# Will this change to a Trainium2 kernel pass its check?

The kernel runs 3 model parts in a row (bertb, ebf, cerebras) on the 8 cores of one Trainium2 chip. It is written with Tile and Bass and kept as a source tree under src/, which a build step joins into one file. The check builds it, runs it in the instruction-level simulator with the race detector on, and compares the outputs with a reference. The source before the change passes.

## The change

~~~diff
--- a/src/bertb/config.py
+++ b/src/bertb/config.py
@@ -4,7 +4,7 @@
 A_TOKENS, B_TOKENS = 512, 768
 A, B = 64, 96
 GROUP = {"A": 4, "B": 6}
-PARTS = (("A", 384, 2), ("B", 0, 3))
+PARTS = (("B", 0, 3), ("A", 384, 2))
 SHARD = ("core_a", "core_b")
 def shard_spec():
     by_head = (None, SHARD)
--- a/src/bertb/ffn.py
+++ b/src/bertb/ffn.py
@@ -5,23 +5,22 @@
 from src.common.types import AF, P
 from src.common.views import tile_of
 M = FF // P
-def up(ctx):
+OWN = {"A": A, "B": B}
+def up(ctx, part):
     nc, mem = ctx.nc, ctx.mem
-    cols, ring = ctx.share["b.cols"], Ring(mem, range(8))
+    cols, ring = ctx.share["b.cols"], Ring(mem, (2, 3, 6, 7))
     for m in range(M):
-        ps = ring.next(P, A + B)
-        accumulate(nc, ps[:], ((tile_of(mem["b.wup"][:, k, :], m, M), mem["b.x1T"][:, k, :]) for k in range(KT)))
-        last = nc.scalar.activation(mem["b.hid"][:, m, :], ps[:], AF.Gelu_apprx_tanh, bias=cols.col("up", m), scale=1.0)
-    return last
+        ps = ring.next(P, OWN[part])
+        accumulate(nc, ps[:], ((tile_of(mem["b.wup"][:, k, :], m, M), mem[f"b.x1T{part}"][:, k, :]) for k in range(KT)))
+        nc.scalar.activation(mem[f"b.hid{part}"][:, m, :], ps[:], AF.Gelu_apprx_tanh, bias=cols.col("up", m), scale=1.0)
 def down(ctx, part):
-    nc, mem = ctx.nc, ctx.mem
-    first, n = (0, B) if part == "B" else (B, A)
+    nc, mem, n = ctx.nc, ctx.mem, OWN[part]
     r, small = mem[f"b.r{part}"], mem[f"b.small{part}"]
-    ps = mem.bank(0 if part == "B" else 2, (n, D))
+    ps = mem.bank(0, (n, D))
     for a, size in chunks(D, 512):
-        terms = [(mem["b.hid"][:, k, first : first + n], mem["b.wdown"][:, k, a : a + size]) for k in range(M)]
+        terms = [(mem[f"b.hid{part}"][:, k, :], mem["b.wdown"][:, k, a : a + size]) for k in range(M)]
         accumulate(nc, ps[:, a : a + size], [*terms, (ctx.consts.ones[0:1, :n], mem["b.rows"][:, 1, a : a + size])])
     evac.add(nc, r[:], ps[:], r[:])
-    norms.stats(ctx, r[:], small)
+    norms.stats(ctx, r[:], small, "pool")
     norms.apply(ctx, r[:], small, (mem[f"b.y{part}"][:],), mem["b.gm"], mem["b.bm"], r[:])
 
--- a/src/bertb/plan.py
+++ b/src/bertb/plan.py
@@ -21,8 +21,6 @@
         Buf("b.wo", (8, D), "b.in", "b.mix"),
         Buf("b.wup", (KT, FF), "b.in", "b.up"),
         Buf("b.wdown", (FF // 128, D), "b.in", "b.down"),
-        Buf("b.hid", (FF // 128, A + B), "b.up", "b.down"),
-        Buf("b.x1T", (KT, A + B), "b.mix", "b.up"),
         *(Buf(f"b.{n}", (D,), "b.in", "b.mix", parts=B) for n in ("ga", "ba")),
         *(Buf(f"b.{n}", (D,), "b.in", "b.down", parts=B) for n in ("gm", "bm")),
     ]
@@ -33,6 +31,8 @@
             Buf(f"b.own{part}", (D,), "b.in", "b.mix", parts=own),
             Buf(f"b.r{part}", (D,), "b.mix", "b.down", F32, parts=own),
             Buf(f"b.h{part}", (D,), "b.mix", "b.up", parts=own),
+            Buf(f"b.x1T{part}", (KT, own), "b.mix", "b.up"),
+            Buf(f"b.hid{part}", (FF // 128, own), "b.up", "b.down"),
             Buf(f"b.y{part}", (D,), "b.down", "e.merge", parts=own),
             Buf(f"b.small{part}", (16,), "b.mix", "b.down", F32, parts=own),
         ]
--- a/src/bertb/proj.py
+++ b/src/bertb/proj.py
@@ -10,7 +10,7 @@
     nc, mem = ctx.nc, ctx.mem
     n = B if part == "B" else A
     got, own, r, h, small = (mem[f"b.{k}{part}"] for k in ("got", "own", "r", "h", "small"))
-    ps = mem.bank(0 if part == "A" else 2, (n, D))
+    ps = mem.bank(0, (n, D))
     for a, size in chunks(D, 512):
         terms = [(ctx.consts.ones[0:1, :n], mem["b.rows"][:, 0, a : a + size])]
         for slot, parts in ((0, P), (1, 64)):
@@ -18,9 +18,8 @@
             terms += [(mine[g], mem["b.wo"][:parts, slot * 4 + g, a : a + size]) for g in range(4)]
         last = accumulate(nc, ps[:, a : a + size], terms)
     evac.add(nc, r[:], ps[:], own[:])
-    norms.stats(ctx, r[:], small)
+    norms.stats(ctx, r[:], small, "act" if part == "B" else "pool")
     norms.apply(ctx, r[:], small, (h[:], r[:]), mem["b.ga"], mem["b.ba"], r[:])
-    first = 0 if part == "B" else B
-    to_features(ctx, Ring(mem, (4 if part == "A" else 5,)), h[:], mem["b.x1T"][:, :, first : first + n], "act")
+    to_features(ctx, Ring(mem, (4 if part == "A" else 5,)), h[:], mem[f"b.x1T{part}"][:], "act")
     return last
 
--- a/src/bertb/qkv.py
+++ b/src/bertb/qkv.py
@@ -34,7 +34,7 @@
                 out = mem["b.kT"][base : base + 64, 2 * slot + base // 64, start : start + n]
                 evac.add_bias(ctx.nc, "act", out, ps[base : base + 64], cols.col(f"k{slot}", 0, 64, base))
     own = HALF * (ctx.pid % 2)
-    for start, n in ((384, 256), (0, 384)):
+    for start, n in ((0, 384), (384, 256)):
         for slot, parts in ((0, P), (1, 64)):
             ps = _project(ctx, acc, "q", slot, parts, xT[:, :, bass.ds(own + start, n)])
             for base in range(0, parts, 64):
--- a/src/common/consts.py
+++ b/src/common/consts.py
@@ -2,7 +2,7 @@
 from src.common.types import ALU, EPS, F32, P
 def buffers(first, last):
     return [Buf("k.ident", (P,), first, last), Buf("k.ones", (P,), first, last),
-            Buf("k.eps", (1,), first, last, F32), Buf("k.zeros", (4,), first, last)]
+            Buf("k.power", (1,), first, last, F32), Buf("k.eps", (1,), first, last, F32), Buf("k.zeros", (4,), first, last)]
 class Consts:
     def __init__(self, ctx):
         nc, mem = ctx.nc, ctx.mem
@@ -10,7 +10,8 @@
         nc.gpsimd.memset(self.ident[:], 0.0)
         nc.gpsimd.affine_select(out=self.ident[:], in_=self.ident[:], compare_op=ALU.not_equal, fill=1.0, base=0, pattern=[[-1, P]], channel_multiplier=1)
         nc.vector.memset(self.ones[:], 1.0)
-        self.eps, self.zeros = mem["k.eps"], mem["k.zeros"]
+        self.eps, self.zeros, self.power = mem["k.eps"], mem["k.zeros"], mem["k.power"]
+        nc.vector.memset(self.power[:], -0.5)
         nc.vector.memset(self.eps[:], EPS)
         nc.vector.memset(self.zeros[:], 0.0)
 
--- a/src/common/norms.py
+++ b/src/common/norms.py
@@ -1,7 +1,7 @@
 from src.common.order import follow
 from src.common.types import AF, ALU
 CHUNK = 384
-def stats(ctx, x, small):
+def stats(ctx, x, small, root="act"):
     nc, n = ctx.nc, x.shape[0]
     width = x.shape[1]
     pieces = -(-width // CHUNK)
@@ -9,9 +9,13 @@
     for c in range(pieces):
         nc.vector.bn_stats(out=raw[:, c, :], in_=x[:, c * CHUNK : min(width, (c + 1) * CHUNK)])
     nc.vector.bn_aggr(out=small[:n, 0:2], in_=raw)
-    inverse_root(ctx, small[:n, 1:2])
-def inverse_root(ctx, var):
+    inverse_root(ctx, small[:n, 1:2], root)
+def inverse_root(ctx, var, root="act"):
     nc, n = ctx.nc, var.shape[0]
+    if root == "pool":
+        nc.gpsimd.tensor_tensor(out=var, in0=var, in1=ctx.consts.eps[:n, :], op=ALU.add)
+        nc.gpsimd.tensor_tensor(out=var, in0=var, in1=ctx.consts.power[:n, :], op=ALU.pow)
+        return
     nc.scalar.activation(var, var, AF.Ln, bias=ctx.consts.eps[:n, :], scale=1.0)
     nc.scalar.activation(var, var, AF.Exp, scale=-0.5)
 def tables(ctx, after=None):
--- a/src/ebf/consts.py
+++ b/src/ebf/consts.py
@@ -6,6 +6,9 @@
     nc.gpsimd.affine_select(out=flip[:], in_=flip[:], compare_op=ALU.not_equal, fill=1.0, base=1 - TILE, pattern=[[1, TILE]], channel_multiplier=1)
     nc.gpsimd.memset(mask[:], 0.0)
     nc.gpsimd.memset(mask[:, HALO : HALO + T], 1.0)
+def edges_of_gathered(ctx):
+    ctx.nc.gpsimd.memset(ctx.mem["e.xh"][:, 0], 0.0)
+    ctx.nc.gpsimd.memset(ctx.mem["e.xh"][:, 9], 0.0)
 def diagonals(ctx):
     nc, cols, diag = ctx.nc, ctx.share["t.cols"], ctx.mem["e.diag"]
     for i in range(cols.n):
--- a/src/ebf/norm.py
+++ b/src/ebf/norm.py
@@ -10,9 +10,7 @@
 def gather(ctx, y):
     nc, mem = ctx.nc, ctx.mem
     small, xn, xnT, xh = mem["e.small"], mem["e.xn"], mem["e.xnT"], mem["e.xh"]
-    nc.gpsimd.memset(xh[:, 0], 0.0)
-    nc.gpsimd.memset(xh[:, 9], 0.0)
-    norms.stats(ctx, y[:], small)
+    norms.stats(ctx, y[:], small, "pool")
     norms.center(ctx, y[:], small, xn[:])
     to_features(ctx, Ring(mem, (4,)), xn[:], xnT[:].rearrange("p k (u m) -> p k u m", m=GROUP), "dve", true_order)
     exchange.all_gather(ctx, xh[:, 1:9], xnT[:], "R p k t -> S p R k t")
--- a/src/ebf/plan.py
+++ b/src/ebf/plan.py
@@ -8,8 +8,8 @@
         Buf("e.raw", (112,), "b.in", "b.mix"),
         Buf("e.cols", (112,), "b.in", "e.down", F32),
         Buf("t.raw", (120,), "b.in", "b.mix"),
-        Buf("t.cols", (120,), "b.in", "b.up", F32),
-        Buf("e.diag", ((TAPS + MERGE_TAPS) * m, 128), "b.up", "e.merge"),
+        Buf("t.cols", (120,), "b.in", "e.in", F32),
+        Buf("e.diag", ((TAPS + MERGE_TAPS) * m, 128), "e.x", "e.merge"),
         Buf("e.flip", (TILE,), "b.in", "e.att"),
         Buf("e.mask", (WIN + 8 * OWN,), "b.in", "e.merge"),
         Buf("e.bias", (HEADS, TILES, T), "b.mix", "e.att", parts=TILE),
@@ -25,7 +25,7 @@
         Buf("e.wmdown", (MUP // 128, D), "e.qkv", "e.down"),
         Buf("e.xn", (D,), "b.down", "e.x", parts=OWN),
         Buf("e.xnT", (KT, OWN), "b.down", "e.in"),
-        Buf("e.xh", (10, KT, OWN), "b.down", "e.in"),
+        Buf("e.xh", (10, KT, OWN), "b.mix", "e.in"),
         Buf("e.edge", (KT, 8), "e.x", "e.x"),
         Buf("e.ha", (KT, T), "e.x", "e.att"),
         Buf("e.hq", (KT, 8 * Q), "e.x", "e.qkv"),
--- a/src/schedule.py
+++ b/src/schedule.py
@@ -33,20 +33,23 @@
     stage(ctx)
     b_att.run(ctx)
     stage(ctx)
-    for part in "AB":
+    for part in "BA":
         b_proj.send(ctx, part)
     for name in ("e.cols", "t.cols", "c.cols"):
         ctx.share[name].convert(ctx)
     e_consts.early(ctx)
-    b_proj.run(ctx, "A")
+    e_consts.edges_of_gathered(ctx)
+    stage(ctx)
     landed = b_proj.run(ctx, "B")
     e_loads.w_in(ctx, 0, landed)
     e_loads.attention(ctx, landed)
-    norms.tables(ctx, b_ffn.up(ctx))
-    e_consts.diagonals(ctx)
+    b_ffn.up(ctx, "B")
+    b_proj.run(ctx, "A")
+    b_ffn.down(ctx, "B")
+    stage(ctx)
+    e_norm.gather(ctx, ctx.mem["b.yB"])
     e_loads.output(ctx, None)
-    b_ffn.down(ctx, "B")
-    e_norm.gather(ctx, ctx.mem["b.yB"])
+    b_ffn.up(ctx, "A")
     b_ffn.down(ctx, "A")
     stage(ctx)
 def ebf(ctx):
@@ -55,6 +58,7 @@
     e_qkv.prepare(ctx)
     e_loads.merge(ctx, landed)
     e_norm.all_tokens(ctx)
+    e_consts.diagonals(ctx)
     e_local.expand(ctx, 1)
     e_local.center(ctx)
     last = e_local.expand(ctx, 0)
~~~

## Review

The change reorders the parts in src/schedule.py and splits b.hid and b.x1T. What order do the stages and calls have in src/schedule.py before the change?

~~~text
$ cat -n src/schedule.py | sed -n '1,80p'
1	from contextlib import ExitStack
2	from src.bertb import attention as b_att, ffn as b_ffn, loads as b_loads, output as b_out, plan as b_plan, proj as b_proj, qkv as b_qkv
3	from src.cerebras import attention as c_att, ffn as c_ffn, loads as c_loads, norm as c_norm, pick as c_pick, plan as c_plan, proj as c_proj, qkv as c_qkv
4	from src.common import consts, norms
5	from src.common.arena import Arena
6	from src.common.context import Ctx
7	from src.common.order import stage
8	from src.common.stream import Stream
9	from src.ebf import attention as e_att, consts as e_consts, ffn as e_ffn, loads as e_loads, local as e_local, merge as e_merge, norm as e_norm, plan as e_plan, qkv as e_qkv
10	STAGES = (*b_plan.STAGES, *e_plan.STAGES, *c_plan.STAGES)
11	def buffers():
12	    return [*consts.buffers(STAGES[0], STAGES[-1]), *b_plan.buffers(), *e_plan.buffers(), *c_plan.buffers()]
13	def run(tc, ins, outs):
14	    with ExitStack() as stack:
15	        mem = Arena(tc, stack, buffers(), STAGES)
16	        ctx = Ctx(tc, {k: v[:] for k, v in ins.items()}, [o[:] for o in outs], mem, tc.nc.partition_id())
17	        ctx.stream = Stream(ctx)
18	        ctx.consts = consts.Consts(ctx)
19	        bert(ctx)
20	        ebf(ctx)
21	        cerebras(ctx)
22	def bert(ctx):
23	    b_loads.first(ctx)
24	    b_qkv.prepare(ctx)
25	    b_loads.second(ctx)
26	    e_loads.vectors(ctx)
27	    c_loads.vectors(ctx)
28	    b_loads.third(ctx)
29	    ctx.share["b.cols"].convert(ctx, "act")
30	    norms.tables(ctx)
31	    b_qkv.run(ctx)
32	    e_loads.w_in(ctx, 1)
33	    stage(ctx)
34	    b_att.run(ctx)
35	    stage(ctx)
36	    for part in "AB":
37	        b_proj.send(ctx, part)
38	    for name in ("e.cols", "t.cols", "c.cols"):
39	        ctx.share[name].convert(ctx)
40	    e_consts.early(ctx)
41	    b_proj.run(ctx, "A")
42	    landed = b_proj.run(ctx, "B")
43	    e_loads.w_in(ctx, 0, landed)
44	    e_loads.attention(ctx, landed)
45	    norms.tables(ctx, b_ffn.up(ctx))
46	    e_consts.diagonals(ctx)
47	    e_loads.output(ctx, None)
48	    b_ffn.down(ctx, "B")
49	    e_norm.gather(ctx, ctx.mem["b.yB"])
50	    b_ffn.down(ctx, "A")
51	    stage(ctx)
52	def ebf(ctx):
53	    e_norm.own_window(ctx)
54	    landed = e_norm.edges(ctx)
55	    e_qkv.prepare(ctx)
56	    e_loads.merge(ctx, landed)
57	    e_norm.all_tokens(ctx)
58	    e_local.expand(ctx, 1)
59	    e_local.center(ctx)
60	    last = e_local.expand(ctx, 0)
61	    for part in "BA":
62	        b_out.send(ctx, part, landed)
63	    e_loads.ffn(ctx, last)
64	    norms.tables(ctx, last)
65	    e_local.normalize(ctx)
66	    e_qkv.run(ctx)
67	    for part in "BA":
68	        b_out.store(ctx, part)
69	    stage(ctx)
70	    e_att.run(ctx)
71	    stage(ctx)
72	    e_att.send(ctx)
73	    e_local.convolve(ctx)
74	    e_local.project(ctx)
75	    landed = e_merge.attention_output(ctx)
76	    c_loads.first(ctx, landed)
77	    c_loads.second(ctx, landed)
78	    c_att.mask(ctx)
79	    c_pick.make(ctx)
80	    e_merge.run(ctx, ctx.mem["b.yB"])
~~~

src/schedule.py lines 36 to 51 gave the old order: both b_proj runs before one b_ffn.up, then diagonals. How does src/common/arena.py place buffers by stage and hand out PSUM banks?

~~~text
$ cat -n src/common/arena.py | sed -n '1,73p'
1	from dataclasses import dataclass
2	from random import Random
3	from src.common.types import BF16, F32, P, size_of
4	SBUF_BYTES = 212_800
5	BANK_BYTES = 2048
6	TRIES = 400
7	BANKS = 8
8	@dataclass(frozen=True)
9	class Buf:
10	    name: str
11	    free: tuple
12	    first: str
13	    last: str
14	    dtype: object = BF16
15	    parts: int = P
16	    @property
17	    def nbytes(self):
18	        n = size_of(self.dtype)
19	        for f in self.free:
20	            n *= f
21	        return -(-n // 32) * 32
22	def assign(bufs, stages):
23	    at = {s: i for i, s in enumerate(stages)}
24	    spans = {b.name: (at[b.first], at[b.last]) for b in bufs}
25	    assert len(spans) == len(bufs) and all(a <= b for a, b in spans.values())
26	    order, dice, worst = sorted(bufs, key=lambda b: (-b.nbytes, b.name)), Random(1), None
27	    for _ in range(TRIES):
28	        offsets, worst = _place(order, spans)
29	        if worst is None:
30	            return offsets
31	        order.remove(worst)
32	        order.insert(dice.randrange(max(1, len(order) // 2)), worst)
33	    raise AssertionError(f"arena: {worst.name} ({worst.nbytes} B) does not fit in {worst.first}..{worst.last}")
34	def _place(order, spans):
35	    placed, offsets = [], {}
36	    for b in order:
37	        first, last = spans[b.name]
38	        spot = 0
39	        for low, high, a, z in sorted(placed):
40	            if a <= last and first <= z:
41	                if spot + b.nbytes <= low:
42	                    break
43	                spot = max(spot, high)
44	        if spot + b.nbytes > SBUF_BYTES:
45	            return None, b
46	        placed.append((spot, spot + b.nbytes, first, last))
47	        offsets[b.name] = spot
48	    return offsets, None
49	class Arena:
50	    def __init__(self, tc, stack, bufs, stages):
51	        self.offsets = assign(bufs, stages)
52	        self.bufs = {b.name: b for b in bufs}
53	        self.sbuf = stack.enter_context(tc.sbuf_pool(name="arena", bufs=1))
54	        self.psum = stack.enter_context(tc.psum_pool(name="banks", bufs=1))
55	        self.tiles, self.count = {}, 0
56	    def __getitem__(self, name):
57	        if name not in self.tiles:
58	            b = self.bufs[name]
59	            self.tiles[name] = self.sbuf.tile([b.parts, *b.free], b.dtype, name=name.replace(".", "_"), offset=self.offsets[name])
60	        return self.tiles[name]
61	    def fresh(self, name):
62	        self.tiles.pop(name, None)
63	        return self[name]
64	    def bank(self, first, shape, dtype=F32):
65	        self.count += 1
66	        return self.psum.tile(list(shape), dtype, name=f"bank{first}_{self.count}", offset=first * BANK_BYTES)
67	class Ring:
68	    def __init__(self, arena, slots):
69	        self.arena, self.slots, self.turn = arena, list(slots), 0
70	    def next(self, *shape, dtype=F32):
71	        slot = self.slots[self.turn % len(self.slots)]
72	        self.turn += 1
73	        return self.arena.fresh(slot) if isinstance(slot, str) else self.arena.bank(slot, shape, dtype)
~~~

src/common/arena.py lines 34 to 48 place by first fit over stage spans alone. Which buffers does src/ebf/plan.py declare, with which first and last stages?

~~~text
$ cat -n src/ebf/plan.py | sed -n '1,58p'
1	from src.common.arena import Buf
2	from src.common.types import F32
3	from src.ebf.config import D, GATE, HEADS, KT, MERGE_TAPS, MUP, OWN, PAIR, Q, T, TAPS, TILE, TILES, WIN
4	STAGES = ("e.x", "e.in", "e.qkv", "e.att", "e.conv", "e.mix", "e.merge", "e.up", "e.down")
5	def buffers():
6	    m = GATE // 128
7	    out = [
8	        Buf("e.raw", (112,), "b.in", "b.mix"),
9	        Buf("e.cols", (112,), "b.in", "e.down", F32),
10	        Buf("t.raw", (120,), "b.in", "b.mix"),
11	        Buf("t.cols", (120,), "b.in", "b.up", F32),
12	        Buf("e.diag", ((TAPS + MERGE_TAPS) * m, 128), "b.up", "e.merge"),
13	        Buf("e.flip", (TILE,), "b.in", "e.att"),
14	        Buf("e.mask", (WIN + 8 * OWN,), "b.in", "e.merge"),
15	        Buf("e.bias", (HEADS, TILES, T), "b.mix", "e.att", parts=TILE),
16	        *(Buf(f"e.w{n}", (KT, HEADS * 64), "b.mix", "e.att") for n in "qkv"),
17	        Buf("e.rows", (2, D), "b.in", "e.down", parts=1),
18	        Buf("e.bv", (HEADS * 64,), "b.in", "e.att"),
19	        Buf("e.win1", (KT, GATE), "b.att", "e.in"),
20	        Buf("e.win0", (KT, GATE), "b.mix", "e.in"),
21	        Buf("e.wo", (8, D), "e.x", "e.mix"),
22	        Buf("e.wout", (m, D), "b.down", "e.conv"),
23	        Buf("e.wmerge", (m, D), "e.x", "e.merge"),
24	        Buf("e.wmup", (KT, MUP), "e.qkv", "e.up"),
25	        Buf("e.wmdown", (MUP // 128, D), "e.qkv", "e.down"),
26	        Buf("e.xn", (D,), "b.down", "e.x", parts=OWN),
27	        Buf("e.xnT", (KT, OWN), "b.down", "e.in"),
28	        Buf("e.xh", (10, KT, OWN), "b.down", "e.in"),
29	        Buf("e.edge", (KT, 8), "e.x", "e.x"),
30	        Buf("e.ha", (KT, T), "e.x", "e.att"),
31	        Buf("e.hq", (KT, 8 * Q), "e.x", "e.qkv"),
32	        Buf("e.hg", (KT, WIN), "e.x", "e.in"),
33	        Buf("e.both", (2 * m, WIN), "e.in", "e.conv"),
34	        Buf("e.kT", (2, T), "e.qkv", "e.att"),
35	        Buf("e.qT", (HEADS, 8 * Q), "e.qkv", "e.att"),
36	        Buf("e.v", (T // 128, HEADS, 128), "e.qkv", "e.att"),
37	        *(Buf(f"e.p{i}", (T,), "e.att", "e.att", parts=TILE) for i in range(4)),
38	        *(Buf(f"e.pT{i}", (T // 128, 8 * Q), "e.att", "e.att") for i in range(2)),
39	        Buf("e.peak", (4,), "e.att", "e.att", F32),
40	        *(Buf(f"e.{n}", (8 * Q,), "e.att", "e.att", F32, parts=64) for n in ("log", "inv")),
41	        Buf("e.mix", (8, 2, Q), "e.att", "e.merge"),
42	        Buf("e.got", (8, 2, Q), "e.att", "e.mix"),
43	        Buf("e.cen", (m, WIN), "e.in", "e.conv"),
44	        Buf("e.sq", (m, WIN), "e.in", "e.qkv"),
45	        Buf("e.rstd", (WIN,), "e.qkv", "e.qkv"),
46	        Buf("e.var", (WIN,), "e.qkv", "e.qkv", F32),
47	        Buf("e.z", (m, PAIR), "e.conv", "e.conv"),
48	        Buf("e.pair", (2 * KT, PAIR), "e.conv", "e.merge"),
49	        Buf("e.sum", (2 * KT, OWN), "e.merge", "e.merge"),
50	        Buf("e.hid", (MUP // 128, OWN), "e.up", "e.down"),
51	        Buf("e.hT", (KT, OWN), "e.merge", "e.up"),
52	        Buf("e.h", (D,), "e.merge", "e.up", parts=OWN),
53	        Buf("e.r", (D,), "e.merge", "e.down", F32, parts=OWN),
54	        Buf("e.t", (D,), "e.merge", "e.merge", F32, parts=OWN),
55	        Buf("e.y", (2, D), "e.down", "c.up", parts=OWN),
56	        Buf("e.small", (16,), "b.down", "e.down", F32, parts=OWN),
57	    ]
58	    return out + [Buf(f"e.{n}", (D,), "e.x", "e.merge", parts=OWN) for n in ("gm", "bm")]
~~~

src/ebf/plan.py gave its spans. Which buffers and stages does src/bertb/plan.py declare?

~~~text
$ cat -n src/bertb/plan.py | sed -n '1,39p'
1	from src.bertb.config import A, A_TOKENS, B, B_TOKENS, D, FF, GROUP, HEADS, KT, T
2	from src.common.arena import Buf
3	from src.common.types import F32
4	STAGES = ("b.in", "b.qkv", "b.att", "b.mix", "b.up", "b.down")
5	def buffers():
6	    out = [
7	        *(Buf(f"b.x{part}{half}", (m // 2, D), "b.in", "b.qkv") for half in range(2) for part, m in GROUP.items()),
8	        Buf("b.xT", (KT, T), "b.in", "b.att"),
9	        *(Buf(f"b.w{n}", (KT, HEADS * 64), "b.in", "b.att") for n in "qkv"),
10	        Buf("b.bv", (HEADS * 64,), "b.in", "b.att"),
11	        Buf("b.raw", (32,), "b.in", "b.qkv"),
12	        Buf("b.cols", (32,), "b.in", "b.up", F32),
13	        Buf("b.rows", (2, D), "b.in", "b.down", parts=1),
14	        Buf("b.kT", (HEADS, T), "b.qkv", "b.att"),
15	        Buf("b.qT", (HEADS, T // 2), "b.qkv", "b.att"),
16	        Buf("b.v", (T // 128, HEADS, 128), "b.qkv", "b.att"),
17	        *(Buf(f"b.pT{i}", (T // 128, 384), "b.att", "b.att") for i in range(2)),
18	        Buf("b.part", (2, 3, 3), "b.att", "b.att", F32),
19	        Buf("b.top", (2, 3), "b.att", "b.att"),
20	        *(Buf(f"b.{n}", (384,), "b.att", "b.att", F32, parts=64) for n in ("log", "inv")),
21	        Buf("b.wo", (8, D), "b.in", "b.mix"),
22	        Buf("b.wup", (KT, FF), "b.in", "b.up"),
23	        Buf("b.wdown", (FF // 128, D), "b.in", "b.down"),
24	        Buf("b.hid", (FF // 128, A + B), "b.up", "b.down"),
25	        Buf("b.x1T", (KT, A + B), "b.mix", "b.up"),
26	        *(Buf(f"b.{n}", (D,), "b.in", "b.mix", parts=B) for n in ("ga", "ba")),
27	        *(Buf(f"b.{n}", (D,), "b.in", "b.down", parts=B) for n in ("gm", "bm")),
28	    ]
29	    for part, tokens, own in (("A", A_TOKENS, A), ("B", B_TOKENS, B)):
30	        out += [
31	            Buf(f"b.mix{part}", (8, 2, own // 2), "b.att", "b.mix"),
32	            Buf(f"b.got{part}", (2, 8, own // 2), "b.att", "b.mix"),
33	            Buf(f"b.own{part}", (D,), "b.in", "b.mix", parts=own),
34	            Buf(f"b.r{part}", (D,), "b.mix", "b.down", F32, parts=own),
35	            Buf(f"b.h{part}", (D,), "b.mix", "b.up", parts=own),
36	            Buf(f"b.y{part}", (D,), "b.down", "e.merge", parts=own),
37	            Buf(f"b.small{part}", (16,), "b.mix", "b.down", F32, parts=own),
38	        ]
39	    return out
~~~

src/ebf/plan.py and src/bertb/plan.py gave the spans. In the new order up for B starts b.hidB before proj A reads b.wo (last stage b.mix). What do stage and follow do in src/common/order.py?

~~~text
$ cat -n src/common/order.py | sed -n '1,8p'
1	from concourse import mybir
2	def depend(ctx, later, earlier, sync):
3	    kind = mybir.DependencyClass.Sync if sync else mybir.DependencyClass.NoSync
4	    ctx.tc.add_manual_dep(later, earlier.name, mybir.DependencyInfo(kind, mybir.DependencyReason.DATA), reason="order of the queues and links")
5	def follow(ctx, later, earlier, sync=True):
6	    depend(ctx, later.ins, earlier.ins, sync)
7	def stage(ctx):
8	    ctx.tc.no_sync_barrier()
~~~

Which buffers and stages does src/cerebras/plan.py add to the arena?

~~~text
$ cat -n src/cerebras/plan.py | sed -n '1,41p'
1	from src.cerebras.config import COLS, D, HM, KH, KT, OWN, PACK, SLOTS, T, TILES
2	from src.common.arena import Buf
3	from src.common.types import F32
4	STAGES = ("c.x", "c.qkv", "c.att", "c.proj", "c.norm", "c.up", "c.down", "c.out")
5	def buffers():
6	    return [
7	        *(Buf(f"c.w{n}", (KT, 256), "e.conv", "c.qkv") for n in "qkv"),
8	        Buf("c.wup", (KT, HM * 128), "e.conv", "c.up"),
9	        Buf("c.wo", (KT, COLS), "e.mix", "c.proj"),
10	        Buf("c.wdown", (HM, D), "e.mix", "c.down"),
11	        Buf("c.raw", (64,), "b.in", "b.mix"),
12	        Buf("c.cols", (64,), "b.in", "c.up", F32),
13	        Buf("c.bv", (256,), "e.mix", "c.qkv"),
14	        Buf("c.rows", (2, COLS), "b.in", "c.out", parts=1),
15	        Buf("c.mask", (384,), "e.mix", "c.att"),
16	        Buf("c.xn", (768,), "e.down", "c.x", parts=OWN),
17	        Buf("c.xnT", (KH, OWN), "e.down", "c.qkv"),
18	        Buf("c.xh", (8, KH, OWN), "e.down", "c.x"),
19	        Buf("c.hT", (KT, SLOTS * OWN), "c.x", "c.qkv"),
20	        Buf("c.kT", (2, T), "c.qkv", "c.att"),
21	        Buf("c.qT", (2, T), "c.qkv", "c.att"),
22	        Buf("c.v", (TILES, 2, 128), "c.qkv", "c.att"),
23	        *(Buf(f"c.p{i}", (T,), "c.att", "c.att") for i in range(3)),
24	        *(Buf(f"c.pT{i}", (TILES, 128), "c.att", "c.att") for i in range(3)),
25	        *(Buf(f"c.peak{i}", (3,), "c.att", "c.att", F32) for i in range(3)),
26	        Buf("c.mix", (3, 128), "c.att", "c.norm"),
27	        Buf("c.got", (8, 3, 128), "c.att", "c.proj"),
28	        Buf("c.x3", (8, COLS), "e.down", "c.proj", parts=OWN),
29	        Buf("c.pick", (2 * 128 + OWN,), "e.merge", "c.proj", parts=OWN),
30	        Buf("c.res", (TILES, COLS), "c.proj", "c.out", F32),
31	        Buf("c.pack", (TILES, PACK), "c.proj", "c.up", F32),
32	        Buf("c.all", (8, TILES, PACK), "c.proj", "c.norm", F32),
33	        Buf("c.small", (TILES, 2), "c.norm", "c.norm", F32),
34	        Buf("c.x2", (TILES, D), "c.norm", "c.norm"),
35	        Buf("c.h2T", (KT, T), "c.norm", "c.up"),
36	        Buf("c.hid", (HM, T), "c.up", "c.down"),
37	        Buf("c.part", (TILES, D), "c.down", "c.out"),
38	        *(Buf(f"c.sums{t}", (8, COLS), "c.down", "c.out") for t in range(TILES)),
39	        *(Buf(f"c.y{t}", (COLS,), "c.out", "c.out") for t in range(TILES)),
40	        *(Buf(f"c.ys{t}", (D,), "c.down", "c.out") for t in range(TILES)),
41	    ]
~~~

src/schedule.py before the change gave the order, src/common/arena.py the placement rule. What do the docs say about offset pools, and tiles whose bytes a later tile takes?

~~~text
$ grep -rnE 'offset=|same bytes|overlapping tile|stale|releas' docs
(library or docs, not printed)
~~~

The docs grep pointed to docs/trainium-docs/programming-models/02-tile.md line 48 for hand-placed tiles, and line 62 names one way to a deadlock. What happens when an old tile is used after a newer one took its bytes?

~~~text
$ cat -n docs/trainium-docs/programming-models/02-tile.md | sed -n '46,68p'
(library or docs, not printed)
~~~

Line 48 of 02-tile.md showed that a first write waits for the last use of earlier tiles on its bytes. b.yB is now written before a new barrier that b.wup, b.cols and b.x1TA outlive. The change also puts a pow tensor_tensor on gpsimd in src/common/norms.py. Which lines in the libraries say whether Pool accepts pow?

~~~text
$ grep -rnE '\bpow\b' lib/concourse
(library or docs, not printed)
~~~

Lines 55 to 64 of lib/concourse/numerics/gpsimd.py showed pow as a Pool operation. Hazards: b.hidB on b.wo, e.xn and e.wout on tiles that up for A reads, b.yB on b.wup across the new stage. Placement of b.yB over b.wup would make a cycle if the barrier holds up for A behind down for B. Which lines of the library describe the barrier?

~~~text
$ grep -rnE 'no_sync_barrier|Deadlock detected|BassTileRelease' lib/concourse
(library or docs, not printed)
~~~

The library grep pointed to lib/concourse/tile_rust.pyi line 823 for the barrier. Which lines of src read or write b.wup and the b.y tiles, so that the last use of the first and the first write of the second are known?

~~~text
$ grep -rnE 'b\.wup|b\.y|FF =|def size_of' src
src/schedule.py:49:    e_norm.gather(ctx, ctx.mem["b.yB"])
src/schedule.py:80:    e_merge.run(ctx, ctx.mem["b.yB"])
src/common/types.py:11:def size_of(dtype):
src/bertb/config.py:1:T, D, FF = 1280, 768, 3072
src/bertb/output.py:6:    src = ctx.mem[f"b.y{part}"]
src/bertb/plan.py:22:        Buf("b.wup", (KT, FF), "b.in", "b.up"),
src/bertb/plan.py:36:            Buf(f"b.y{part}", (D,), "b.down", "e.merge", parts=own),
src/bertb/ffn.py:13:        accumulate(nc, ps[:], ((tile_of(mem["b.wup"][:, k, :], m, M), mem["b.x1T"][:, k, :]) for k in range(KT)))
src/bertb/ffn.py:26:    norms.apply(ctx, r[:], small, (mem[f"b.y{part}"][:],), mem["b.gm"], mem["b.bm"], r[:])
src/bertb/loads.py:31:    weight(ctx, "b.wup", "bertb_w_up", 3)
~~~

src/bertb/ffn.py line 13 reads b.wup in up and line 26 writes b.yB through norms.apply. Does the barrier at lib/concourse/tile_rust.pyi line 823 keep every later instruction behind earlier ones on each engine?

~~~text
$ cat -n lib/concourse/tile_rust.pyi | sed -n '806,826p'
(library or docs, not printed)
~~~

The stub at lib/concourse/tile_rust.pyi lines 821 to 824 answers yes within one basic block and outside a tile_critical body: on each engine the instructions traced earlier keep their place before those traced after the call, and no waits are added. Loops, branches and block() sections that follow a later strict barrier lose that order, unless no_sync_barrier is called again after the strict barrier. First-fit placement, retries included and worked by hand, likely puts b.yB inside b.wup. Does the check stop on that cycle?

## Verdict

1. The change splits up by part, as down already was: up B, proj A and down B run, then a new stage(ctx), then gather, up A and down A.
2. src/bertb/plan.py line 22 ends b.wup at b.up; line 36 begins b.yB at b.down. src/common/arena.py line 40 therefore lets them share bytes. Before, the single up (src/schedule.py line 45) read b.wup before down B (line 48) wrote b.yB.
3. Now up A reads b.wup behind the barrier while down B writes b.yB ahead of it. If the bytes of the two tiles meet, the Tile page, line 48, makes that write wait for the last use of b.wup, while the barrier, under the conditions in lib/concourse/tile_rust.pyi lines 821 to 824, keeps up A behind down B: a cycle.
4. Placement by hand: b.wup takes 6*3072*2 = 36864 bytes at 36864. The first tries likely overflow 212800 by small buffers; a retry (arena.py lines 31 and 32) likely moves b.yB forward, before c.wk, to 67584, inside b.wup. The random draws were not printed, so this step is likely, not certain.
5. b.hidB on b.wo, and e.xn or e.wout on tiles of up A, meet within one stage, so they likely only wait. pow is a Pool operation; the Pool's handling of pow stays unread. The cycle weighs most.

Forecast: deadlock.

## The check

~~~text
tile_stack_bertb_ebf_cerebras.py: 45 modules, 1698 lines
E   concourse.bass_interp.DeadlockException: Deadlock detected!
E   Tile b_yB_1469 (needed by I-1471, InstTensorScalarPtr from src/common/norms.py:29) is waiting for a slot of tag 'offset=67584 bytes=1536 bufs=1 align_bytes=32' of pool 'arena' (bufs=1); live tiles on the bytes of that tag's free slots: b_wup_186.
E   If tiles on the same bytes must be live at the same time, give one of them other bytes, for example with offset= or a larger ring window.
Core 0 deadlocked waiting for tile slot b_yB_1469 (space=SB, bytes=196608, tag=Some("offset=67584 bytes=1536 bufs=1 align_bytes=32_arena_95")) in I-1471
(cores stuck: [0]; every core's waits and its program are in check.log)
1 failed
~~~

## Finding the cause

The check stopped on the forecast cycle: b_yB at offset 67584 waits for b_wup. Spans in src/bertb/plan.py let b.yB, first b.down, lie on b.wup, last b.up. Does starting the span of b.yB at b.up, so that src/common/arena.py keeps the two apart, let the kernel pass?

The message names tile b_yB waiting for a slot of tag 'offset=67584 bytes=1536', on whose bytes tile b_wup is live. src/bertb/plan.py ends b.wup at b.up and begins b.y{part} at b.down, so src/common/arena.py line 40 lets them share bytes. The change in src/schedule.py runs down B, which writes b.yB through norms.apply, then a new stage(ctx), then up A, which still reads b.wup. The write of b.yB must wait for that last read, while the barrier keeps up A behind down B, so neither can go first. Part B now enters down before part A has run up. Tile b.yA is written after up A and can keep its span.

~~~diff
--- a/src/bertb/plan.py
+++ b/src/bertb/plan.py
@@ -33,7 +33,7 @@
             Buf(f"b.h{part}", (D,), "b.mix", "b.up", parts=own),
             Buf(f"b.x1T{part}", (KT, own), "b.mix", "b.up"),
             Buf(f"b.hid{part}", (FF // 128, own), "b.up", "b.down"),
-            Buf(f"b.y{part}", (D,), "b.down", "e.merge", parts=own),
+            Buf(f"b.y{part}", (D,), "b.up" if part == "B" else "b.down", "e.merge", parts=own),
             Buf(f"b.small{part}", (16,), "b.mix", "b.down", F32, parts=own),
         ]
     return out
~~~

The build likely finds a placement in which b.yB shares no byte with b.wup, b.cols or b.x1TA, the tile slot cycle likely disappears, and the kernel likely passes. The main risk left is that the placement search in src/common/arena.py finds no fit, which is unlikely.

~~~text
tile_stack_bertb_ebf_cerebras.py: 45 modules, 1698 lines
Relative error of output 0 in the simulator: 2.595e-03
Relative error of output 1 in the simulator: 4.678e-03
Relative error of output 2 in the simulator: 5.329e-03
1 passed
~~~

## Why

In src/bertb/plan.py the span of b.wup ended at b.up and that of b.yB began at b.down, so src/common/arena.py could give them common bytes. The changed src/schedule.py traces down for B, which writes b.yB, before a new stage(ctx), and up for A, which still reads b.wup, after it. The build stopped with b_yB at offset 67584 waiting while b_wup was live on those bytes. Starting b.yB at b.up, with the changed schedule kept, passed; no run removed the barrier alone, so its share is not isolated. In these runs, tracing a tile's write before a barrier, on bytes of another tile still read after it, failed; tracing all those reads before the write, as in the source before the change, or giving the two tiles separate bytes, as in the fix, held.

Read before the verdict: src/schedule.py:1-80, src/common/arena.py:1-73, src/ebf/plan.py:1-58, src/bertb/plan.py:1-39, src/common/order.py:1-8, src/cerebras/plan.py:1-41, docs/trainium-docs/programming-models/02-tile.md:46-68, lib/concourse/tile_rust.pyi:806-826.
